# Will this change to a Trainium2 kernel pass its check?

The kernel runs 3 model parts in a row (llama1b, internvit, internlm) on the 8 cores of one Trainium2 chip. It is written with Tile and Bass and kept as a source tree under src/, which a build step joins into one file. The check builds it, runs it in the instruction-level simulator with the race detector on, and compares the outputs with a reference. The source before the change passes.

## The change

~~~diff
--- a/src/internlm/plan.py
+++ b/src/internlm/plan.py
@@ -1,7 +1,7 @@
 from src.internlm.config import D, HID, KD, KH
 PLAN = [
     ("m.w_gate0", 8 * HID, 2, "l.up1b", "m.up"), ("m.w_up0", 8 * HID, 2, "l.up1b", "m.up"), ("m.w_gate1", 8 * HID, 2, "l.down1", "m.up"),
-    ("m.w_up1", 8 * HID, 2, "l.down1", "m.up"), ("m.w_down", 2 * D * 2, 4, "m.up", "m.down"),
+    ("m.w_up1", 8 * HID, 2, "l.down1", "m.up"), ("m.w_down", 2 * D * 2, 4, "v.attn", "m.down"),
     ("m.h", 2048, 1, "v.up", "v.down"), ("m.junk", 2048, 1, "v.up", "v.down"), ("m.own", 8 * 32, 1, "v.up", "v.down"),
     ("m.all", 8 * 256, 1, "v.up", "v.down"), ("m.hT", KD * 192, 1, "v.down", "m.up"),
     ("m.g", 384, 4, "m.up", "m.up"), ("m.hidT", KH * 192, 1, "m.up", "m.down"),
--- a/src/llama1b/plan.py
+++ b/src/llama1b/plan.py
@@ -3,7 +3,7 @@
     ("l.w_q", KD * COLS * 2, 1, "load", "l.attn0"), ("l.w_k", KD * 128, 1, "load", "l.qkv"), ("l.w_kv", KD * 256, 1, "l.qkv", "l.attn0"), ("l.w_v", KD * 128, 1, "load", "l.qkv"),
     ("l.w_o", 2 * D * 2, 8, "load", "l.up0b"), ("l.w_gate0", 8 * HID, 2, "l.attn0", "l.up1"), ("l.w_up0", 8 * HID, 2, "l.attn1", "l.up1"),
     ("l.w_gate1", 8 * HID, 2, "l.up0", "l.up1b"), ("l.w_up1", 8 * HID, 2, "l.up0", "l.up1b"),
-    ("l.w_down", 2 * D * 2, 4, "l.down0", "v.attn"),
+    ("l.w_down", 2 * D * 2, 4, "l.down0", "l.down1"),
     ("l.x", D * 2, 3, "load", "load"), ("l.x1h", D * 2, 3, "load", "l.qkv"), ("l.junk", D * 2, 1, "load", "l.attn0"), ("l.g_raw", 32, 1, "load", "load"), ("l.g_a", 64, 1, "load", "l.qkv"), ("l.r", 64, 1, "load", "l.attn0"),
     ("l.xT0", KD * HALF * 2, 1, "load", "l.qkv"), ("l.xT1", KD * HALF * 2, 1, "load", "l.attn0"), ("l.diag", 512, 3, "load", "l.attn0"),
     ("l.trig", TILES * 64, 2, "load", "l.qkv"), ("l.trig4", TILES * 256, 2, "load", "l.qkv"), ("l.trigT", T * 2, 2, "load", "l.attn0"), ("l.trigR", HALF * 4, 4, "load", "l.attn0"),
@@ -11,9 +11,9 @@
     ("l.q", 2 * HALF * 2, 2, "l.qkv", "l.up0"), ("l.k", T * 4, 1, "l.qkv", "l.up0"), ("l.v", TILES * 128, 1, "l.qkv", "l.up0"),
     ("l.p", T * 2, 4, "l.attn0", "l.up0"), ("l.pT", T * 2, 3, "l.attn0", "l.up0"), ("l.stat", 32, 4, "l.attn0", "l.up0"), ("l.mix", 512, 2, "l.attn0", "l.up0"),
     ("l.mixT", 2 * HALF * 2, 2, "l.attn0", "l.up0"), ("l.mixO", 2 * (2 * HALF + 16), 2, "l.attn0", "l.up0b"), ("l.res", WIDE * 2, 2, "l.attn0", "l.up0b"),
-    ("l.x1", WIDE * 4, 2, "l.attn1", "v.up"), ("l.g_m", WIDE * 2, 2, "l.attn0", "l.up0b"), ("l.h", WIDE * 2, 1, "l.attn1", "l.up0b"), ("l.hT", KD * 48 * 2, 2, "l.attn1", "l.up0b"),
+    ("l.x1", WIDE * 4, 2, "l.attn1", "v.oproj"), ("l.g_m", WIDE * 2, 2, "l.attn0", "l.up0b"), ("l.h", WIDE * 2, 1, "l.attn1", "l.up0b"), ("l.hT", KD * 48 * 2, 2, "l.attn1", "l.up0b"),
     ("l.sq", WIDE, 1, "l.attn1", "l.up0b"), ("l.hA0", 4 * HALF * 2, 4, "l.attn1", "l.down0"), ("l.hA1", 4 * HALF * 2, 4, "l.up0b", "l.up1b"),
-    ("l.g", HALF * 4, 4, "l.up0", "l.up1b"), ("l.hid0", KH * HALF * 2, 1, "l.up0", "l.down1"), ("l.hid1", KH * HALF * 2, 1, "l.up1", "v.attn"),
-    ("l.send", 3 * WIDE, 4, "l.down0", "v.oproj"), ("l.recv", 3 * WIDE, 4, "l.down0", "v.up"), ("l.y0", WIDE * 2, 1, "l.up1", "end"), ("l.y1", WIDE * 2, 1, "v.oproj", "end"),
+    ("l.g", HALF * 4, 4, "l.up0", "l.up1b"), ("l.hid0", KH * HALF * 2, 1, "l.up0", "l.down1"), ("l.hid1", KH * HALF * 2, 1, "l.up1", "l.down1"),
+    ("l.send", 3 * WIDE, 4, "l.down0", "v.qkv"), ("l.recv", 3 * WIDE, 4, "l.down0", "v.oproj"), ("l.y0", WIDE * 2, 1, "l.up1", "end"), ("l.y1", WIDE * 2, 1, "v.oproj", "end"),
 ]
 
--- a/src/schedule.py
+++ b/src/schedule.py
@@ -113,11 +113,10 @@
         weave(down.share(k, s, 0, 1, 1, banks), v_norm.run(k, v, 1, s.y[0], "internvit_g_a", "internvit_b_a", (6, 7), x), 0.3)
     with opened(k, down.landing(k, s, 0, 1), 2) as x:
         down.send(x, s, 0, 1)
-    s.out.send([((1, 0), s.y[0], place(1, 0) * 64)])
-    s.out.store((0, 0), (1, 0))
-    down.section(k, s, 1, 1, (0,), banks)
-    with opened(k, down.landing(k, s, 1, 1, (0,))) as x:
-        down.send(x, s, 1, 1, (0,))
+    s.out.store((0, 0))
+    down.section(k, s, 1, 1, (0, 1), banks)
+    with opened(k, down.landing(k, s, 1, 1), 2) as x:
+        down.send(x, s, 1, 1)
     drain(v_qkv.run(k, v, 0, Banks(k.arena, "vqkv", 0, 4)))
     k.warm.run(7, 6)
     enter("v.qkv")
@@ -127,15 +126,18 @@
     enter, x0 = k.arena.enter, s.y[0]
     enter("v.attn")
     v_weights.rows(k, v, "v.rows_m", ("b_down", "ls_m"))
+    k.stream.after = v.last_flip
+    m_weights.down(k, m)
+    k.stream.after = None
     v_attend.start(k, v)
     v_oproj.start(k, v)
-    attention, rest = v_attend.run(k, v), down.share(k, s, 1, 1, 1, Banks(k.arena, "y", 7, 1))
+    attention, warm = v_attend.run(k, v), k.warm.steps(7)
     with opened(k, [v.mixA[0][:]]) as x:
-        weave_steps(attention, rest, 1.8, 10)
+        weave_steps(attention, warm, 1, 10)
         v_attend.send(x, v, 0)
     with opened(k, [v.mixA[1][:]]) as x:
-        weave_steps(attention, rest, 1.8, 6)
-        drain(attention, rest)
+        weave_steps(attention, warm, 2, 6)
+        drain(attention)
         v_attend.send(x, v, 1)
     enter("v.oproj")
     s.y.append(k.arena.get("l.y1", [P, WIDE], BF16))
@@ -144,10 +146,9 @@
         o = v_oproj.run(k, v, 1, x0, 6)
         advance(o, 9)
         drain(v_norm.run(k, v, 0, v.x1, "internvit_g_m", "internvit_b_m", (0, 1), x), o)
-    with opened(k, down.landing(k, s, 1, 1, (1,))) as x:
-        down.send(x, s, 1, 1, (1,))
-    down.total(k, s, 0, 1, Banks(k.arena, "total", 2, 2))
-    k.warm.run(2, 8)
+    for half in range(2):
+        down.total(k, s, half, 1, Banks(k.arena, "total", 2, 2))
+    k.warm.run(2, 6)
 def internvit_mlp(k, s, v, m):
     enter = k.arena.enter
     enter("v.up")
@@ -159,8 +160,7 @@
     with opened(k, [v.recv[:, 0:1, :]]) as x:
         drain(v_down.share(k, v, [1], banks))
         v_down.send(x, v, [1])
-    down.total(k, s, 1, 1, Banks(k.arena, "total", 6, 2))
-    k.warm.run(5, 4)
+    k.warm.run(7, 6)
     ups = v_up.run(k, v, 1, banks)
     with opened(k, m_norm.landing(k, m)) as x:
         v_down.total(k, v, [1], sums)
@@ -173,14 +173,10 @@
     m_norm.gain(k, m)
 def finish(k, s, v, m):
     y1, sums = collect.Collector(k, "y1", k.outs[1], (2, 3), 1024), Banks(k.arena, "sum", 4, 2)
-    rest = [((h, 1), s.y[1], place(h, 1) * 64) for h in range(2)]
+    rest = [((1, 0), s.y[0], place(1, 0) * 64), *(((h, 1), s.y[1], place(h, 1) * 64) for h in range(2))]
     s.out.send(rest)
     k.arena.enter("m.up")
     ups = m_up.run(k, m, Banks(k.arena, "mup", 0, 4))
-    advance(ups, 1)
-    k.stream.after = m.last_up
-    m_weights.down(k, m)
-    k.stream.after = None
     s.out.store(*(block for block, _, _ in rest))
     advance(ups, 110)
     v_down.total(k, v, [2], sums)
~~~

## Review

The diff moves the second half of the llama down exchange into one send and loads m.w_down in v.attn. Which calls stand before and after the changed lines, and which stages are entered between them?

~~~text
$ cat -n src/schedule.py | sed -n '75,150p'
75	        weights.up(k, s, 1, s.last_up)
76	        weave(ups, attention, 0.1, 0, 40)
77	        attend.send(x, s, 1)
78	    enter("l.up0b")
79	    with opened(k, oproj.landing(k, s, 1), 4) as x:
80	        advance(ups, 64)
81	        weave(ups, oproj.run(k, s, 1, x, 0), 0.6, 0, 70)
82	    enter("l.down0")
83	    weights.down(k, s)
84	    with opened(k, down.landing(k, s, 0, 0), 2) as x:
85	        drain(ups)
86	        down.section(k, s, 0, 0, (0, 1), Banks(k.arena, "y", 0, 4))
87	        down.send(x, s, 0, 0)
88	    enter("l.up1")
89	    v_weights.attention(k, v)
90	    s.y = [k.arena.get("l.y0", [P, WIDE], BF16)]
91	    up.start(k, s, 1)
92	    ups = up.run(k, s, 1, range(4), Banks(k.arena, "gu", 0, 4), 2)
93	    advance(ups, 64)
94	    with opened(k, v_norm.landing(k, v, 0, "A"), 2) as x:
95	        down.total(k, s, 0, 0, Banks(k.arena, "total", 6, 2))
96	        weave(ups, v_norm.run(k, v, 0, s.y[0], "internvit_g_a", "internvit_b_a", (6, 7), x), 0.1)
97	    s.out = collect.Collector(k, "y0", k.outs[0], (3, 3), WIDE)
98	    s.out.send([((0, 0), s.y[0], place(0, 0) * 64)])
99	    enter("l.up1b")
100	    m_weights.up(k, m, 0)
101	    up.section(k, s, 1, range(4, 8), Banks(k.arena, "gu", 0, 6), 3)
102	    enter("l.down1")
103	    v_weights.mlp(k, v)
104	    m_weights.up(k, m, 1)
105	    v_qkv.start(k, v)
106	    banks = Banks(k.arena, "y", 0, 4)
107	    with opened(k, down.landing(k, s, 1, 0), 2) as x:
108	        down.section(k, s, 1, 0, (0, 1), banks)
109	        down.send(x, s, 1, 0)
110	    down.section(k, s, 0, 1, (0,), banks)
111	    down.total(k, s, 1, 0, Banks(k.arena, "total", 4, 2))
112	    with opened(k, v_norm.landing(k, v, 1, "A"), 2) as x:
113	        weave(down.share(k, s, 0, 1, 1, banks), v_norm.run(k, v, 1, s.y[0], "internvit_g_a", "internvit_b_a", (6, 7), x), 0.3)
114	    with opened(k, down.landing(k, s, 0, 1), 2) as x:
115	        down.send(x, s, 0, 1)
116	    s.out.send([((1, 0), s.y[0], place(1, 0) * 64)])
117	    s.out.store((0, 0), (1, 0))
118	    down.section(k, s, 1, 1, (0,), banks)
119	    with opened(k, down.landing(k, s, 1, 1, (0,))) as x:
120	        down.send(x, s, 1, 1, (0,))
121	    drain(v_qkv.run(k, v, 0, Banks(k.arena, "vqkv", 0, 4)))
122	    k.warm.run(7, 6)
123	    enter("v.qkv")
124	    v_weights.rows(k, v, "v.rows_a", ("b_o", "ls_a"))
125	    drain(v_qkv.run(k, v, 1, Banks(k.arena, "vqkv", 0, 4)))
126	def internvit_attention(k, s, v, m):
127	    enter, x0 = k.arena.enter, s.y[0]
128	    enter("v.attn")
129	    v_weights.rows(k, v, "v.rows_m", ("b_down", "ls_m"))
130	    v_attend.start(k, v)
131	    v_oproj.start(k, v)
132	    attention, rest = v_attend.run(k, v), down.share(k, s, 1, 1, 1, Banks(k.arena, "y", 7, 1))
133	    with opened(k, [v.mixA[0][:]]) as x:
134	        weave_steps(attention, rest, 1.8, 10)
135	        v_attend.send(x, v, 0)
136	    with opened(k, [v.mixA[1][:]]) as x:
137	        weave_steps(attention, rest, 1.8, 6)
138	        drain(attention, rest)
139	        v_attend.send(x, v, 1)
140	    enter("v.oproj")
141	    s.y.append(k.arena.get("l.y1", [P, WIDE], BF16))
142	    with opened(k, v_norm.landing(k, v, 0, "B"), 2) as x:
143	        drain(v_oproj.run(k, v, 0, x0, 7))
144	        o = v_oproj.run(k, v, 1, x0, 6)
145	        advance(o, 9)
146	        drain(v_norm.run(k, v, 0, v.x1, "internvit_g_m", "internvit_b_m", (0, 1), x), o)
147	    with opened(k, down.landing(k, s, 1, 1, (1,))) as x:
148	        down.send(x, s, 1, 1, (1,))
149	    down.total(k, s, 0, 1, Banks(k.arena, "total", 2, 2))
150	    k.warm.run(2, 8)
~~~

Lines 106-125 showed two whole exchanges (1,0), (0,1) before (1,1), half of which was sent only after attention at lines 147-148; no stage is entered between lines 102 and 123. The hunks change calls of down.landing, down.send and down.total. Which tiles do they use?

~~~text
$ cat -n src/llama1b/down.py | sed -n '1,60p'
1	from src.common import owners, pipeline
2	from src.common.base import ALU, BF16, P
3	from src.common.matmul import chain, links
4	from src.llama1b.config import KH, WIDE, place
5	def landing(k, s, half, block, ns=(0, 1)):
6	    new = [k.arena.get("l.recv", [P, 3, 512], BF16) for _ in ns]
7	    s.recv.setdefault((half, block), []).extend(new)
8	    return [t[:] for t in new]
9	def products(s, half, block, j, n):
10	    at = block * WIDE + n * 512
11	    return [(s.hid[half][:, f, j * P : (j + 1) * P], s.w_down[f][:, at : at + 512]) for f in range(KH)]
12	def share(k, s, half, block, n, banks):
13	    send = s.send[half, block, n] = k.arena.get("l.send", [P, 3, 512], BF16)
14	    for j in range(3):
15	        ps = banks.get([P, 512])
16	        yield from links(k, ps[:], products(s, half, block, j, n))
17	        halve(k, send[:, j, :], ps[:], j % 2)
18	def section(k, s, half, block, ns, banks):
19	    engines, jobs = (k.nc.vector, k.nc.scalar), []
20	    for n in ns:
21	        send = s.send[half, block, n] = k.arena.get("l.send", [P, 3, 512], BF16)
22	        for j in range(3):
23	            lane = len(jobs) % 2
24	            step = lambda ps, dst=send[:, j, :], lane=lane: halve(k, dst, ps[0][:], lane)
25	            jobs.append(pipeline.Job([products(s, half, block, j, n)], [(engines[lane], step)], [send]))
26	    pipeline.run(k, f"down{half}{block}{ns[0]}", jobs, banks, 512, [s.hid[half], *s.w_down.pieces], lanes=2, depth=4)
27	def halve(k, dst, src, lane):
28	    if lane:
29	        return k.nc.scalar.mul(dst, src, 0.5)
30	    return k.nc.vector.tensor_scalar(out=dst, in0=src, scalar1=0.5, scalar2=None, op0=ALU.mult)
31	def send(x, s, half, block, ns=(0, 1)):
32	    for n in ns:
33	        x.scatter((s.recv[half, block][n][:], s.send[half, block, n][:], "R (S i) j f -> S (R i) j f"))
34	def total(k, s, half, block, banks):
35	    nc, at = k.nc, place(half, block) * owners.FOLD
36	    rows = slice(at, at + owners.FOLD)
37	    for n in range(2):
38	        ps, cols = banks.get([P, 512]), slice(n * 512, (n + 1) * 512)
39	        chain(k, ps[rows, :], ((k.consts.picker(j), s.recv[half, block][n][:, j, :]) for j in range(3)), at=at)
40	        nc.vector.tensor_tensor(out=s.y[block][rows, cols], in0=ps[rows, :], in1=s.x1[half][rows, cols], op=ALU.add)
~~~

The stage bounds of l.x1, l.send, l.recv, l.hid1, l.w_down and m.w_down change in the diff. How does src/common/arena.py place tiles, and what does it make a tile wait on when it takes bytes that another tile had?

~~~text
$ cat -n src/common/arena.py | sed -n '1,75p'
1	from random import Random
2	from src.common.base import F32, size_of
3	LIMIT = 207 * 1024
4	ALIGN = 64
5	BANK = 2048
6	def up(n):
7	    return -(-n // ALIGN) * ALIGN
8	def fit(rows, at):
9	    placed, where, out = [], {}, []
10	    for row in rows:
11	        name, size, copies, first, last = row
12	        total, a, b = up(size) * copies, at[first], at[last]
13	        offset = 0
14	        for lo, hi in sorted((o, o + n) for o, n, c, d in placed if not (d < a or b < c)):
15	            if offset + total <= lo:
16	                break
17	            offset = max(offset, hi)
18	        placed.append((offset, total, a, b))
19	        where[name] = (offset, up(size), copies)
20	        if offset + total > LIMIT:
21	            out.append(row)
22	    return where, out
23	def pack(rows, order):
24	    at, dice = {stage: i for i, stage in enumerate(order)}, Random(1)
25	    rows = sorted(rows, key=lambda r: -up(r[1]) * r[2])
26	    for _ in range(3000):
27	        where, out = fit(rows, at)
28	        if not out:
29	            return where
30	        row = dice.choice(out)
31	        n = rows.index(row)
32	        rows.insert(dice.randrange(max(n, 1)), rows.pop(n))
33	    live = {s: sum(up(r[1]) * r[2] for r in rows if at[r[3]] <= at[s] <= at[r[4]]) for s in order}
34	    raise AssertionError(f"the buffers do not fit; bytes live in each stage: {live}")
35	class Arena:
36	    def __init__(self, tc, stack, rows, order):
37	        self.where, self.order, self.now = pack(rows, order), order, 0
38	        self.life = {name: (order.index(first), order.index(last)) for name, _, _, first, last in rows}
39	        self.sbuf = stack.enter_context(tc.sbuf_pool(name="arena", bufs=1))
40	        self.psum = stack.enter_context(tc.psum_pool(name="banks", bufs=1))
41	        self.turn = {}
42	    def enter(self, stage):
43	        self.now = self.order.index(stage)
44	    def get(self, name, shape, dtype):
45	        first, last = self.life[name]
46	        assert first <= self.now <= last, f"{name} in stage {self.order[self.now]}"
47	        offset, size, copies = self.where[name]
48	        n = self.turn[name] = self.turn.get(name, -1) + 1
49	        free = size_of(dtype)
50	        for d in shape[1:]:
51	            free *= d
52	        assert free <= size, f"{name}: {free} > {size} bytes"
53	        return self.sbuf.tile(list(shape), dtype, offset=offset + n % copies * size, name=name.replace(".", "_"))
54	    def bank(self, first, shape, dtype=F32, name="bank"):
55	        return self.psum.tile(list(shape), dtype, offset=first * BANK, name=name)
56	class Banks:
57	    def __init__(self, arena, name, first, count, width=1):
58	        self.arena, self.name, self.width = arena, name, width
59	        self.starts, self.n = list(range(first, first + count, width)), 0
60	    def get(self, shape, dtype=F32):
61	        start = self.starts[self.n % len(self.starts)]
62	        self.n += 1
63	        return self.arena.bank(start, shape, dtype, self.name)
~~~

Arena.get at lines 44-53 checks the stage at allocation and takes offset plus turn modulo copies; l.send and l.recv keep 4 copies, and the waits are left to sbuf.tile. The diff sets k.stream.after to v.last_flip. What does src/common/stream.py do with after, and on which queue?

~~~text
$ cat -n src/common/stream.py | sed -n '1,60p'
1	from src.common import order
2	from src.common.base import BF16, P
3	RING = 20
4	class Stream:
5	    def __init__(self, tc):
6	        self.tc, self.n, self.after = tc, 0, None
7	        self.sems = [tc.alloc_semaphore(f"weights{i}") for i in range(RING)]
8	    def start(self, tile, src):
9	        sem, self.n = self.sems[self.n % RING], self.n + 1
10	        with self.tc.tile_critical(name=f"load{self.n}", done={(sem, 16): [tile]}) as section:
11	            self.tc.nc.sync.dma_start(out=tile[:], in_=src).then_inc(sem, 16)
12	        if self.after is not None:
13	            order.behind(self.tc, section, self.after)
14	class Weight:
15	    def __init__(self, pieces):
16	        self.pieces, self.step = pieces, pieces[0].shape[1]
17	    def __getitem__(self, f):
18	        return self.pieces[f // self.step][:, f % self.step]
19	def fetch(k, buffer, src, step):
20	    tiles, pieces = src.shape[0] // P, []
21	    for f in range(0, tiles, step):
22	        pieces.append(k.arena.get(buffer, [P, step, src.shape[1]], BF16))
23	        k.stream.start(pieces[-1], src[f * P : (f + step) * P, :].rearrange("(k p) f -> p k f", p=P))
24	    return Weight(pieces)
25	def halves(k, buffer, src, step, which):
26	    width = src.shape[1] // 2
27	    return fetch(k, f"{buffer}{which}", src[:, which * width : (which + 1) * width], step)
~~~

The diff sets k.stream.after to v.last_flip, drops its setting to m.last_up and weaves k.warm.steps with attention. Where in src/ is each set or read, and is v.last_flip set before v.attn?

~~~text
$ grep -rnE 'last_flip|last_up|stream\.|\.after\b|def steps|weave_steps|warm\.|w_down|after=' src
src/internvit/down.py:14:            yield from links(k, ps[:], ((s.hid[:, f, (j - 1) * P : j * P], s.w_down[f][:, cols]) for f in range(KH)))
src/internvit/down.py:22:            pairs = [(s.hid[:, f, (j - 1) * P : j * P], s.w_down[f][:, cols]) for f in range(KH)]
src/internvit/down.py:25:    pipeline.run(k, "v_down", jobs, banks, 512, [s.hid, *s.w_down.pieces], lanes=2, depth=4)
src/internvit/config.py:15:    "internvit_b_k": (EIGHT,), "internvit_b_v": (EIGHT,), "internvit_w_up": (None, EIGHT), "internvit_b_up": (EIGHT,), "internvit_w_down": (EIGHT, None),
src/internvit/plan.py:4:    ("v.w_o", 4 * D * 2, 2, "l.up1", "v.oproj"), ("v.w_up", KD * HID * 2, 1, "l.down1", "v.up"), ("v.w_down", KH * D * 2, 1, "l.down1", "v.down"),
src/internvit/weights.py:6:        setattr(s, name, stream.fetch(k, "v." + name, k.ins["internvit_" + name], step))
src/internvit/weights.py:8:    for name, step in (("w_up", KD), ("w_down", KH)):
src/internvit/weights.py:9:        setattr(s, name, stream.fetch(k, "v." + name, k.ins["internvit_" + name], step))
src/internvit/weights.py:13:        k.stream.start(row, k.ins["internvit_" + name][:].partition_broadcast(P))
src/internvit/qkv.py:29:        s.last_flip = flip(k, ps[:, t, :], vT[:, t * P : (t + 1) * P])
src/schedule.py:11:from src.common.order import advance, drain, weave, weave_steps
src/schedule.py:39:    k.warm.run(7, 10)
src/schedule.py:55:        weave_steps(attend.run(k, s, 0), rest, 3, 18)
src/schedule.py:72:        weave_steps(ups, attention, 0.1, 52)
src/schedule.py:73:        k.stream.after = s.last_up
src/schedule.py:75:        weights.up(k, s, 1, s.last_up)
src/schedule.py:122:    k.warm.run(7, 6)
src/schedule.py:134:        weave_steps(attention, rest, 1.8, 10)
src/schedule.py:137:        weave_steps(attention, rest, 1.8, 6)
src/schedule.py:150:    k.warm.run(2, 8)
src/schedule.py:163:    k.warm.run(5, 4)
src/schedule.py:181:    k.stream.after = m.last_up
src/schedule.py:183:    k.stream.after = None
src/internlm/down.py:18:            chain(k, ps[:], ((s.hidT[:, f, :], s.w_down[f][:, cols]) for f in range(KH)))
src/internlm/down.py:22:    k.warm.run(5, 8)
src/internlm/config.py:9:SHARDS = {"internlm_w_gate": (None, EIGHT), "internlm_w_up": (None, EIGHT), "internlm_w_down": (EIGHT, None)}
src/internlm/plan.py:4:    ("m.w_up1", 8 * HID, 2, "l.down1", "m.up"), ("m.w_down", 2 * D * 2, 4, "m.up", "m.down"),
src/internlm/up.py:10:                s.last_up = nc.tensor.matmul(ps[:, n, :N], lhsT=lhsT, rhs=s.hT[:, f, :], start=f == 0, stop=f == KD - 1)
src/internlm/weights.py:3:    s.w_gate.append(stream.halves(k, "m.w_gate", k.ins["internlm_w_gate"], 8, which))
src/internlm/weights.py:4:    s.w_up.append(stream.halves(k, "m.w_up", k.ins["internlm_w_up"], 8, which))
src/internlm/weights.py:6:    s.w_down = stream.fetch(k, "m.w_down", k.ins["internlm_w_down"], 2)
src/common/warm.py:8:    def steps(self, bank):
src/common/stream.py:6:        self.tc, self.n, self.after = tc, 0, None
src/common/stream.py:12:        if self.after is not None:
src/common/stream.py:13:            order.behind(self.tc, section, self.after)
src/common/stream.py:23:        k.stream.start(pieces[-1], src[f * P : (f + step) * P, :].rearrange("(k p) f -> p k f", p=P))
src/common/order.py:13:def weave_steps(main, side, rate, steps):
src/llama1b/down.py:11:    return [(s.hid[half][:, f, j * P : (j + 1) * P], s.w_down[f][:, at : at + 512]) for f in range(KH)]
src/llama1b/down.py:26:    pipeline.run(k, f"down{half}{block}{ns[0]}", jobs, banks, 512, [s.hid[half], *s.w_down.pieces], lanes=2, depth=4)
src/llama1b/config.py:17:    "llama1b_w_gate": (None, EIGHT), "llama1b_w_up": (None, EIGHT), "llama1b_w_down": (EIGHT, None),
(51 lines in all)
~~~

The printed lines show v.last_flip set at src/internvit/qkv.py:29, and Stream.start issuing DMAs on the sync engine over a ring of 20 semaphores, ordered behind after. How often does run set last_flip, and what do v_qkv.start and run read?

~~~text
$ cat -n src/internvit/qkv.py | sed -n '1,45p'
1	from src.common.base import ACT, ALU, BF16, F32, P
2	from src.common.flip import flip
3	from src.common.matmul import links
4	from src.internvit.config import COUNT, FIRST, GROUP_TILES, KD, N, TILES
5	from src.internvit.norm import tile
6	def start(k, s):
7	    arena = k.arena
8	    s.q, s.k, s.v = arena.get("v.q", [P, N], BF16), arena.get("v.k", [P, 2, N], BF16), arena.get("v.v", [P, TILES, P], BF16)
9	    for h in range(2):
10	        k.nc.gpsimd.memset(s.k[64 - 64 * h : 128 - 64 * h, h, :], 0.0)
11	    s.b_q = arena.get("v.bq", [P, 1], F32)
12	    k.nc.vector.tensor_scalar(out=s.b_q[:], in0=k.consts.vec("internvit_b_q"), scalar1=0.125, scalar2=None, op0=ALU.mult)
13	def run(k, s, group, banks):
14	    nc, first, count, vec = k.nc, FIRST[group], COUNT[group], k.consts.vec
15	    cols, every = slice(first, first + count), slice(0, P)
16	    vT = k.arena.get("v.vT", [P, count], BF16)
17	    for dsts, w, scale, bias in (
18	        ([(every, s.q[:, cols])], s.w_q, 0.125, s.b_q),
19	        ([(rows, s.k[rows, h, cols]) for h, rows in enumerate((slice(0, 64), slice(64, P)))], s.w_k, 1.0, vec("internvit_b_k")),
20	        ([(every, vT[:])], s.w_v, 1.0, vec("internvit_b_v")),
21	    ):
22	        ps = banks.get([P, count])
23	        yield from links(k, ps[:], ((w[f], tile(s, group, f)) for f in range(KD)))
24	        for rows, dst in dsts:
25	            nc.scalar.activation(out=dst, in_=ps[rows, :], func=ACT.Identity, scale=scale, bias=bias[rows, :])
26	    yield
27	    ps = banks.get([P, GROUP_TILES[group], P], BF16)
28	    for t in range(GROUP_TILES[group]):
29	        s.last_flip = flip(k, ps[:, t, :], vT[:, t * P : (t + 1) * P])
30	    nc.vector.tensor_copy(s.v[:, first // P : first // P + GROUP_TILES[group], :], ps[:])
~~~

Stream.start at line 13 calls order.behind, and the change uses weave_steps with k.warm.steps. What does behind order: issue only, or a wait across engines; and does weave_steps tolerate the warm generator?

~~~text
$ cat -n src/common/order.py | sed -n '1,50p'
1	from concourse import mybir
2	def behind(tc, later, earlier):
3	    info = mybir.DependencyInfo(mybir.DependencyClass.Sync, mybir.DependencyReason.DATA)
4	    bare = lambda x: x if isinstance(x, mybir.Instruction) else x.ins
5	    tc.add_manual_dep(bare(later), bare(earlier).name, info, reason="order by hand")
6	def drain(*stages):
7	    for stage in stages:
8	        for _ in stage:
9	            pass
10	def advance(stage, steps):
11	    for _ in range(steps):
12	        next(stage, None)
13	def weave_steps(main, side, rate, steps):
14	    due = 0.0
15	    for _ in range(steps):
16	        next(main, None)
17	        due += rate
18	        while due >= 1:
19	            due -= 1
20	            next(side, None)
21	def weave(main, side, rate, skip=0, steps=10**6):
22	    due = 0.0
23	    for n in range(steps):
24	        if next(main, main) is main:
25	            break
26	        due += rate if n >= skip else 0
27	        while due >= 1:
28	            due -= 1
29	            next(side, None)
30	    drain(side)
~~~

The grep showed src/common/warm.py:8 defining steps and several plan rows. Since arena placement depends on the rows, every plan row and the stage order matter. What do the rows and the stage order say?

~~~text
$ grep -rnE '^ *\("[a-z]+\.|^PLAN|STAGES|ORDER|"v\.attn"|def pack|Arena\(' src
src/internvit/plan.py:2:PLAN = [
src/internvit/plan.py:3:    ("v.w_q", KD * 256, 1, "l.up1", "v.qkv"), ("v.w_k", KD * 256, 1, "l.up1", "v.qkv"), ("v.w_v", KD * 256, 1, "l.up1", "v.qkv"),
src/internvit/plan.py:4:    ("v.w_o", 4 * D * 2, 2, "l.up1", "v.oproj"), ("v.w_up", KD * HID * 2, 1, "l.down1", "v.up"), ("v.w_down", KH * D * 2, 1, "l.down1", "v.down"),
src/internvit/plan.py:5:    ("v.rows_a", D * 2, 2, "v.qkv", "v.oproj"), ("v.rows_m", D * 2, 2, "v.attn", "m.up"), ("v.vT", 768, 2, "l.down1", "v.qkv"), ("v.t", 2048, 2, "v.up", "m.up"),
src/internvit/plan.py:6:    ("v.h", D * 2, 1, "l.up1", "v.up"), ("v.hT", KD * 96, 2, "l.up1", "v.up"), ("v.hA0", KD * 256, 2, "l.up1", "v.qkv"), ("v.hA1", KD * 384, 2, "l.up1", "v.qkv"), ("v.hB0", KD * 256, 2, "v.oproj", "v.up"), ("v.hB1", KD * 384, 2, "v.oproj", "v.up"),
src/internvit/plan.py:7:    ("v.bq", 8, 1, "l.down1", "v.qkv"), ("v.q", N * 2, 1, "l.down1", "v.attn"), ("v.k", N * 4, 1, "l.down1", "v.attn"), ("v.v", TILES * 256, 1, "l.down1", "v.attn"),
src/internvit/plan.py:8:    ("v.p", N * 2, 4, "v.attn", "v.attn"), ("v.pT", N * 2, 3, "v.attn", "v.attn"), ("v.stat", 32, 4, "v.attn", "v.attn"), ("v.mix", 256, 2, "v.attn", "v.attn"),
src/internvit/plan.py:9:    ("v.mixT", 8 * 128, 2, "v.attn", "v.oproj"), ("v.mixA", 8 * 128, 2, "v.attn", "v.oproj"),
src/internvit/plan.py:10:    ("v.x1", D * 4, 1, "v.attn", "m.up"), ("v.hid", KH * N * 2, 1, "v.up", "v.down"),
src/internvit/plan.py:11:    ("v.send", TILES * D * 2, 1, "v.up", "m.up"), ("v.recv", TILES * D * 2, 1, "v.up", "m.up"), ("v.y", D * 2, 1, "v.up", "end"),
src/schedule.py:28:ORDER = "load l.qkv l.attn0 l.attn1 l.up0 l.up0b l.down0 l.up1 l.up1b l.down1 v.qkv v.attn v.oproj v.up v.down m.up m.down end".split()
src/schedule.py:29:IN_ORDER = {mybir.EngineType.PE, mybir.EngineType.Activation, mybir.EngineType.DVE, mybir.EngineType.Pool, mybir.EngineType.SP}
src/schedule.py:128:    enter("v.attn")
src/schedule.py:196:        k.arena = Arena(tc, stack, consts.PLAN + plan.PLAN + v_plan.PLAN + m_plan.PLAN, ORDER)
src/schedule.py:197:        stack.enter_context(tc.manual_schedule(engines=IN_ORDER))
src/internlm/plan.py:2:PLAN = [
src/internlm/plan.py:3:    ("m.w_gate0", 8 * HID, 2, "l.up1b", "m.up"), ("m.w_up0", 8 * HID, 2, "l.up1b", "m.up"), ("m.w_gate1", 8 * HID, 2, "l.down1", "m.up"),
src/internlm/plan.py:4:    ("m.w_up1", 8 * HID, 2, "l.down1", "m.up"), ("m.w_down", 2 * D * 2, 4, "m.up", "m.down"),
src/internlm/plan.py:5:    ("m.h", 2048, 1, "v.up", "v.down"), ("m.junk", 2048, 1, "v.up", "v.down"), ("m.own", 8 * 32, 1, "v.up", "v.down"),
src/internlm/plan.py:6:    ("m.all", 8 * 256, 1, "v.up", "v.down"), ("m.hT", KD * 192, 1, "v.down", "m.up"),
src/internlm/plan.py:7:    ("m.g", 384, 4, "m.up", "m.up"), ("m.hidT", KH * 192, 1, "m.up", "m.down"),
src/internlm/plan.py:8:    ("m.send", D * 2, 1, "v.up", "m.down"), ("m.recv", 8 * 256, 2, "v.up", "m.down"), ("m.sum", 512, 1, "v.up", "m.down"),
src/internlm/plan.py:9:    ("m.x", 256, 1, "v.up", "m.down"), ("m.y", D * 2, 1, "v.up", "m.down"),
src/common/arena.py:23:def pack(rows, order):
src/common/consts.py:11:PLAN = [
src/common/consts.py:12:    ("c.ident", 256, 1, "load", "end"), ("c.mask", 256, 1, "load", "l.up0"), ("c.perm", 256, 1, "load", "l.attn0"), ("c.twice", 256, 2, "load", "l.attn0"), ("c.small", 64, 8, "load", "end"),
src/common/consts.py:13:    ("c.bn", 48, 2, "load", "end"), ("c.rows", 256, 1, "load", "l.attn0"), ("c.vecs", 4 * N_ROWS, 1, "load", "end"), ("c.identf", 512, 1, "load", "l.attn0"),
src/common/consts.py:14:    ("c.onesf", 512, 1, "load", "l.attn0"), ("c.pair", 512, 1, "load", "l.up0b"), ("c.pick", 2 * PICK, 1, "load", "end"), ("c.half", 32, 1, "load", "end"), ("c.row", 256, 1, "load", "end"), ("c.zeros", 1024, 1, "load", "end"),
src/llama1b/config.py:13:PART_ORDER = (0, 2, 1, 3)
src/llama1b/plan.py:2:PLAN = [
src/llama1b/plan.py:3:    ("l.w_q", KD * COLS * 2, 1, "load", "l.attn0"), ("l.w_k", KD * 128, 1, "load", "l.qkv"), ("l.w_kv", KD * 256, 1, "l.qkv", "l.attn0"), ("l.w_v", KD * 128, 1, "load", "l.qkv"),
src/llama1b/plan.py:4:    ("l.w_o", 2 * D * 2, 8, "load", "l.up0b"), ("l.w_gate0", 8 * HID, 2, "l.attn0", "l.up1"), ("l.w_up0", 8 * HID, 2, "l.attn1", "l.up1"),
src/llama1b/plan.py:5:    ("l.w_gate1", 8 * HID, 2, "l.up0", "l.up1b"), ("l.w_up1", 8 * HID, 2, "l.up0", "l.up1b"),
src/llama1b/plan.py:6:    ("l.w_down", 2 * D * 2, 4, "l.down0", "v.attn"),
src/llama1b/plan.py:7:    ("l.x", D * 2, 3, "load", "load"), ("l.x1h", D * 2, 3, "load", "l.qkv"), ("l.junk", D * 2, 1, "load", "l.attn0"), ("l.g_raw", 32, 1, "load", "load"), ("l.g_a", 64, 1, "load", "l.qkv"), ("l.r", 64, 1, "load", "l.attn0"),
src/llama1b/plan.py:8:    ("l.xT0", KD * HALF * 2, 1, "load", "l.qkv"), ("l.xT1", KD * HALF * 2, 1, "load", "l.attn0"), ("l.diag", 512, 3, "load", "l.attn0"),
src/llama1b/plan.py:9:    ("l.trig", TILES * 64, 2, "load", "l.qkv"), ("l.trig4", TILES * 256, 2, "load", "l.qkv"), ("l.trigT", T * 2, 2, "load", "l.attn0"), ("l.trigR", HALF * 4, 4, "load", "l.attn0"),
src/llama1b/plan.py:10:    ("l.qb", HALF * 2, 3, "l.qkv", "l.attn0"), ("l.rot", HALF * 4, 2, "l.qkv", "l.attn0"),
src/llama1b/plan.py:11:    ("l.q", 2 * HALF * 2, 2, "l.qkv", "l.up0"), ("l.k", T * 4, 1, "l.qkv", "l.up0"), ("l.v", TILES * 128, 1, "l.qkv", "l.up0"),
src/llama1b/plan.py:12:    ("l.p", T * 2, 4, "l.attn0", "l.up0"), ("l.pT", T * 2, 3, "l.attn0", "l.up0"), ("l.stat", 32, 4, "l.attn0", "l.up0"), ("l.mix", 512, 2, "l.attn0", "l.up0"),
(49 lines in all)
~~~

order.py shows that order.behind adds a Sync dependency, and qkv.py sets last_flip anew for each tile of a group. In the diff, l.x1 and l.recv leave v.up while m.w_down joins. What constants give the row sizes, and which files define opened, Collector, the warm-up, flip and pipeline.run?

~~~text
$ grep -rnE '^[A-Z][A-Z, _]* = [^{]*$|def (opened|flip|place|scatter|store)\b|class (Collector|Warm|Exchange)|pipeline.*import|^def run\(k, name' src
src/internvit/config.py:2:NAME = "internvit"
src/internvit/config.py:3:D = 1024
src/internvit/config.py:4:TILES = 5
src/internvit/config.py:5:N = TILES * 128
src/internvit/config.py:6:FIRST, COUNT, GROUP_TILES = (0, 256), (256, 384), (2, 3)
src/internvit/config.py:7:ROW, OWN = (16, 0), (32, 48)
src/internvit/config.py:8:KD = D // 128
src/internvit/config.py:9:HEADS = 2
src/internvit/config.py:10:HID = 512
src/internvit/config.py:11:KH = HID // 128
src/internvit/config.py:12:EPS = 1e-6
src/internvit/plan.py:2:PLAN = [
src/schedule.py:8:from src.common.pipeline import Pipelines
src/schedule.py:28:ORDER = "load l.qkv l.attn0 l.attn1 l.up0 l.up0b l.down0 l.up1 l.up1b l.down1 v.qkv v.attn v.oproj v.up v.down m.up m.down end".split()
src/internlm/config.py:2:NAME = "internlm"
src/internlm/config.py:3:N, D = 96, 2048
src/internlm/config.py:4:KD = D // 128
src/internlm/config.py:5:HID = 1024
src/internlm/config.py:6:KH = HID // 128
src/internlm/config.py:7:PART = 128
src/internlm/config.py:8:EPS = 1e-6
src/internlm/plan.py:2:PLAN = [
src/common/flip.py:2:def flip(k, out_psum, src, row=0):
src/common/owners.py:2:RUN = 16
src/common/owners.py:3:HALF_TILES = 3
src/common/owners.py:4:OWN = RUN * HALF_TILES
src/common/owners.py:5:FOLD = 64
src/common/warm.py:3:class Warmer:
src/common/base.py:3:ACT, ALU = mybir.ActivationFunctionType, mybir.AluOpType
src/common/base.py:4:X = mybir.AxisListType.X
src/common/base.py:5:P = 128
src/common/base.py:6:CORES = 8
src/common/base.py:7:GROUP = [list(range(CORES))]
src/common/base.py:8:EIGHT = ("core_a", "core_b", "hbm")
src/common/arena.py:3:LIMIT = 207 * 1024
src/common/arena.py:4:ALIGN = 64
src/common/arena.py:5:BANK = 2048
src/common/stream.py:3:RING = 20
src/common/consts.py:4:MASK = -(2.0**100)
src/common/consts.py:5:ROWS = [
(71 lines in all)
~~~

The diff also edits internvit_mlp and finish, moving the total of (1,1) out of v.up and changing the warm bank from 5 to 7 there. Which PSUM banks do the surrounding v_up, v_down and sum calls hold, and what does finish send and store?

~~~text
$ cat -n src/schedule.py | sed -n '147,206p'
147	    with opened(k, down.landing(k, s, 1, 1, (1,))) as x:
148	        down.send(x, s, 1, 1, (1,))
149	    down.total(k, s, 0, 1, Banks(k.arena, "total", 2, 2))
150	    k.warm.run(2, 8)
151	def internvit_mlp(k, s, v, m):
152	    enter = k.arena.enter
153	    enter("v.up")
154	    v.hid = k.arena.get("v.hid", [P, KH, N], BF16)
155	    v_down.start(k, v)
156	    banks, sums = Banks(k.arena, "up", 0, 4), Banks(k.arena, "sum", 4, 2)
157	    with opened(k, v_norm.landing(k, v, 1, "B"), 2) as x:
158	        weave(v_up.run(k, v, 0, banks), v_norm.run(k, v, 1, v.x1, "internvit_g_m", "internvit_b_m", (6, 7), x), 0.2)
159	    with opened(k, [v.recv[:, 0:1, :]]) as x:
160	        drain(v_down.share(k, v, [1], banks))
161	        v_down.send(x, v, [1])
162	    down.total(k, s, 1, 1, Banks(k.arena, "total", 6, 2))
163	    k.warm.run(5, 4)
164	    ups = v_up.run(k, v, 1, banks)
165	    with opened(k, m_norm.landing(k, m)) as x:
166	        v_down.total(k, v, [1], sums)
167	        weave(ups, m_norm.rows(k, m, v.y[:32, :], 6, x), 0.2)
168	    enter("v.down")
169	    with opened(k, [m_down.landing(k, m), v.recv[:, 1:5, :]], 2) as x:
170	        m_down.send_residual(x, m, v.y[16:32, :])
171	        v_down.section(k, v, [2, 3, 4, 5], banks)
172	        v_down.send(x, v, [2, 3, 4, 5])
173	    m_norm.gain(k, m)
174	def finish(k, s, v, m):
175	    y1, sums = collect.Collector(k, "y1", k.outs[1], (2, 3), 1024), Banks(k.arena, "sum", 4, 2)
176	    rest = [((h, 1), s.y[1], place(h, 1) * 64) for h in range(2)]
177	    s.out.send(rest)
178	    k.arena.enter("m.up")
179	    ups = m_up.run(k, m, Banks(k.arena, "mup", 0, 4))
180	    advance(ups, 1)
181	    k.stream.after = m.last_up
182	    m_weights.down(k, m)
183	    k.stream.after = None
184	    s.out.store(*(block for block, _, _ in rest))
185	    advance(ups, 110)
186	    v_down.total(k, v, [2], sums)
187	    v_down.total(k, v, [3, 4, 5], sums)
188	    y1.send([((0, 0), v.y, 16), ((1, 0), v.y, 64)])
189	    y1.store((0, 0), (1, 0))
190	    drain(ups)
191	    k.arena.enter("m.down")
192	    m_down.run(k, m)
193	def run(tc, ins, outs):
194	    with ExitStack() as stack:
195	        k = SimpleNamespace(tc=tc, nc=tc.nc, ins=ins, outs=outs, exchanges=0, rank=None, stream=Stream(tc), pipelines=Pipelines(tc))
196	        k.arena = Arena(tc, stack, consts.PLAN + plan.PLAN + v_plan.PLAN + m_plan.PLAN, ORDER)
197	        stack.enter_context(tc.manual_schedule(engines=IN_ORDER))
198	        s, v, m = SimpleNamespace(), SimpleNamespace(hA={}), SimpleNamespace(w_gate=[], w_up=[])
199	        llama_mlp(k, s, v, m, llama_attention(k, s))
200	        internvit_attention(k, s, v, m)
201	        internvit_mlp(k, s, v, m)
202	        finish(k, s, v, m)
~~~

Constants give 8 KB pieces for m.w_down. The 71-line grep was cut before opened and Collector. With a ring of 20, the four early loads likely reuse semaphores of l.w_down or v attention weights. In which order are those loaded, and where are semaphores made, waited on and cleared?

~~~text
$ grep -rnE 'for name, step in|for name in|wait_ge|alloc_semaphore|sem_clear|tile_critical|done=|def opened|k\.exchanges|class Collector|weights\.rows|^def (attention|mlp|up|down|rows)\(' src
src/internvit/weights.py:4:def attention(k, s):
src/internvit/weights.py:5:    for name, step in (("w_q", KD), ("w_k", KD), ("w_v", KD), ("w_o", 4)):
src/internvit/weights.py:7:def mlp(k, s):
src/internvit/weights.py:8:    for name, step in (("w_up", KD), ("w_down", KH)):
src/internvit/weights.py:10:def rows(k, s, buffer, names):
src/internvit/weights.py:11:    for name in names:
src/schedule.py:124:    v_weights.rows(k, v, "v.rows_a", ("b_o", "ls_a"))
src/schedule.py:129:    v_weights.rows(k, v, "v.rows_m", ("b_down", "ls_m"))
src/internlm/norm.py:9:def rows(k, s, y, bank, x):
src/internlm/weights.py:2:def up(k, s, which):
src/internlm/weights.py:5:def down(k, s):
src/common/arena.py:6:def up(n):
src/common/stream.py:7:        self.sems = [tc.alloc_semaphore(f"weights{i}") for i in range(RING)]
src/common/stream.py:10:        with self.tc.tile_critical(name=f"load{self.n}", done={(sem, 16): [tile]}) as section:
src/common/collect.py:20:class Collector:
src/common/exchange.py:17:def opened(k, dsts, sems=1):
src/common/exchange.py:18:    k.exchanges += 1
src/common/exchange.py:19:    with k.tc.collective(replica_groups=GROUP, shared_outs=dsts, sems=sems, stream=f"turn{k.exchanges % 2}") as handle:
src/common/pipeline.py:10:        self.sets = [[tc.alloc_semaphore(name(i, j)) for j in range(1 + lanes * STEPS)] for i in range(SETS)]
src/common/pipeline.py:32:    with k.tc.tile_critical(name=name, done=done):
src/common/pipeline.py:36:                nc.tensor.wait_ge(last[(n - depth) % lanes], through(n - depth, (n - depth) % lanes))
src/common/pipeline.py:43:                    engine.wait_ge(last[(n - temps) % lanes], through(n - temps, (n - temps) % lanes))
src/common/pipeline.py:44:                engine.wait_ge(*((pe, (n + 1) * chains) if i == 0 else (after[lane][i - 1], through(n, lane))))
src/build.py:189:    for name in ["src.main", *LOADED]:
src/build.py:193:    for name in order:
src/llama1b/rope.py:6:    for name in ("llama1b_cos", "llama1b_sin"):
src/llama1b/weights.py:13:def up(k, s, which, after):
src/llama1b/weights.py:17:def down(k, s):
~~~

The attention order is w_q, w_k, w_v, w_o, and opened alternates streams turn0 and turn1, so one removed exchange only shifts parity. The diff regroups y0 from sends of 1, 1, 2 and stores of 2, 2 to 1, 3 and 1, 3. How does Collector count those arrivals?

~~~text
$ cat -n src/common/collect.py | sed -n '1,75p'
1	from concourse import mybir
2	from concourse.replica_groups import get_dma_mask_from_physical, logical_to_physical_core_id
3	from src.common.base import BF16, CORES, GROUP
4	from src.common.owners import RUN
5	def route(base, rank):
6	    first = logical_to_physical_core_id(base)
7	    return get_dma_mask_from_physical(logical_to_physical_core_id(base + rank), first), first
8	def to_first(k, wholes, pieces):
9	    tc = k.tc
10	    with tc.collective(replica_groups=GROUP, shared_outs=wholes, sems=1, stream="out", alternate_barrier_sems=True) as handle:
11	        for arm in tc.SwitchCoreId([mybir.EngineType.Pool], n=128):
12	            rank = arm.logical % CORES
13	            base = arm.logical - rank
14	            mask, first = route(base, rank)
15	            for dst, src in pieces(rank):
16	                handle.remote_dma(dst, src, remote_sem=handle.sems[0], pid=first % CORES, routing_id=arm.pa.rid, dma_engine_mask=mask)
17	            if rank == 0:
18	                arrivals = sum(route(base, r)[0].bit_count() * len(pieces(r)) for r in range(CORES))
19	                handle.wait_inc(handle.sems[0], arrivals, acquire=wholes)
20	class Collector:
21	    def __init__(self, k, name, out, tiles, width):
22	        self.k, self.out, self.width, self.blocks, at = k, out, width, {}, 0
23	        for i, n in enumerate(tiles):
24	            for c in range(out.shape[1] // width):
25	                self.blocks[i, c] = k.nc.dram_tensor(f"{name}_{i}_{c}", [n * 128, width], BF16), at * 128
26	            at += n
27	    def send(self, parts):
28	        rows = lambda b: self.blocks[b][0].shape[0] // CORES
29	        view = lambda b, rank: self.blocks[b][0][:, :].rearrange("(j r i) f -> r j i f", r=CORES, i=RUN)[rank]
30	        to_first(self.k, [self.blocks[b][0][:, :] for b, _, _ in parts], lambda rank: [(view(b, rank), t[row : row + rows(b), :]) for b, t, row in parts])
31	    def store(self, *blocks):
32	        nc, k = self.k.nc, self.k
33	        if k.rank is None:
34	            k.rank = nc.sync.partition_id()
35	        for block in blocks:
36	            whole, row = self.blocks[block]
37	            dst = self.out[row : row + whole.shape[0], block[1] * self.width : (block[1] + 1) * self.width]
38	            nc.sync.dma_start(out=dst, in_=whole[:, :], cond=k.rank == 0)
~~~

Collector derives arrivals from the number of pieces at lines 13-19, so sends of 1 and 3 match stores of 1 and 3. Left open are the Arena packing, since the full search was not reproduced, and the exchange and pipeline internals, which were seen only in part. Does the check find any of these faulty?

## Verdict

1. The change sends llama block (1,1) whole in l.down1, totals it in v.oproj, sends y0 (1,0) later and loads m.w_down in v.attn behind v.last_flip.
2. Lifetimes: section (1,1) now ends l.w_down and l.hid1 in l.down1; both totals read l.recv and l.x1 in v.oproj, their new last stage. The four copies of l.recv alternate in pairs, and total(1,0) at line 111 precedes landing(1,1).
3. Weight semaphores weigh most. The ring has 20. Before the first m.w_down load stand rows_m 2, rows_a 2, m.up 4, v.mlp 2, m.up 4 and v.attention 5 (w_o in two pieces), together 19. The four loads therefore reuse the semaphores of the last l.w_down piece, v.w_q, v.w_k and v.w_v. Formerly m.last_up ordered them. Now the flip of group 1 does: qkv.py lines 17-29 put its three weight products before it on the tensor path. The w_o semaphores are not reached.
4. Collector counts arrivals from the pieces of each send, and y0 lives to end, so sends of 1 and 3 are sound.
5. v.up gains 32 KB and loses 8 KB of l.x1 and 12 KB of l.recv. The packing search was not reproduced, so it stays open, likely fitting.
6. One exchange fewer shifts the parity of turn0 and turn1, which still alternate. The exchange internals, pipeline semaphores and the unguarded rows loads stay open, likely harmless.

Forecast: passes.

## The check

~~~text
tile_stack_llama1b_internvit_internlm.py: 41 modules, 1339 lines
Relative error of output 0 in the simulator: 4.191e-03
Relative error of output 1 in the simulator: 5.224e-03
Relative error of output 2 in the simulator: 6.604e-03
1 passed
~~~

## What the pass rests on

The kernel passed, with relative errors of 4.191e-03 to 6.604e-03. The ring reuse behind v.last_flip is the candidate. How do the libraries describe a done semaphore of a tile_critical and its reuse?

~~~text
$ grep -rnE 'SemaphoreRace|done: |done=|reuse.*semaphore|semaphore.*reuse' lib/concourse
(library or docs, not printed)
~~~

Does check.log print the arena placement or anything about the weights semaphores that tells where m.w_down lies?

~~~text
$ grep -rnE 'm_w_down|weights[0-9]+|arena' check.log
4:INFO: coresim shared blob: 0.07GiB/core x 8 cores = 0.54GiB (poisoned at alloc) less 0.17GiB of inputs used in place; top mems: llama1b_w_o=0.01GiB, llama1b_w_up=0.00GiB, llama1b_w_gate=0.00GiB, llama1b_w_down=0.00GiB, internlm_w_up=0.00GiB, internlm_w_gate=0.00GiB, internlm_w_down=0.00GiB, out_0=0.00GiB; the run nee
~~~

The grep in lib/ pointed to tile_rust.pyi at lines 673 and 854; the grep of check.log gave no placement of m.w_down. Does tile_rust.pyi from line 850 on say who must order the reuse of a done semaphore?

~~~text
$ cat -n lib/concourse/tile_rust.pyi | sed -n '850,925p'
(library or docs, not printed)
~~~

That stub gives only the signature and does not show who orders a reuse of a done semaphore. Stream.start reuses a ring of 20, and the four m.w_down loads meet the semaphores of the last l.w_down piece and of v.w_q, v.w_k and v.w_v. Does dropping the dependency on v.last_flip expose that reuse?

Setting k.stream.after to v.last_flip makes the four m.w_down loads wait until the tensor engine has passed the v_qkv products. Without it, the sync engine issues them once the bytes they cover are free, so their increments are likely unordered with the tensor engine's waits on the earlier loads, and a wait could be met by the wrong increment. The kernel should fail with a semaphore race on a weights semaphore.

~~~diff
--- a/src/schedule.py
+++ b/src/schedule.py
@@ -126,7 +126,6 @@
     enter, x0 = k.arena.enter, s.y[0]
     enter("v.attn")
     v_weights.rows(k, v, "v.rows_m", ("b_down", "ls_m"))
-    k.stream.after = v.last_flip
     m_weights.down(k, m)
     k.stream.after = None
     v_attend.start(k, v)
~~~

The build should succeed and the run should end in a SemaphoreRace on one of the weights semaphores that the m.w_down loads share with v.w_q, v.w_k or v.w_v, unless the displaced bytes already order them.

~~~text
tile_stack_llama1b_internvit_internlm.py: 41 modules, 1338 lines
Relative error of output 0 in the simulator: 4.191e-03
Relative error of output 1 in the simulator: 5.224e-03
Relative error of output 2 in the simulator: 6.604e-03
1 passed
~~~

The kernel passed without the dependency, so v.last_flip is not what safety rests on. The four copies of l.recv now hold (0,1) and (1,1) together until v.oproj. What do the docs say of a tile that takes bytes of a tile still to be read later in program order?

~~~text
$ grep -rnE '[Ww]aiting for tile slot|tile slot|overlap.*(tile|offset)|offset=.*(release|wait)|released? (when|after|at|once)|last (use|reader|access)' docs
(library or docs, not printed)
~~~

The grep pointed to programming-models/02-tile.md line 48, where overlapping hand-placed tiles are said to get waits. Does that page say that a read of the older tile after the newer one was written deadlocks the build or reads foreign bytes?

~~~text
$ cat -n docs/trainium-docs/programming-models/02-tile.md | sed -n '46,52p'
(library or docs, not printed)
~~~

Line 48 says that a tile placed with offset= is first written only after the last use of the tiles written before it in the same place; the lines read name no deadlock. With 2 copies, landing(1,1) would take the bytes of landing(0,1), whose total is emitted in v.oproj. How does the kernel end with 2 copies of l.recv?

Four copies of l.recv keep the two tiles of block (0,1) apart from the two of (1,1) until both totals read them in v.oproj. Earlier pairs are totalled before the next landing reuses their slots (lines 95, 107, 111, 114). With 2 copies, the exchange of (1,1) in l.down1 must wait for the last use of the (0,1) tiles, which is down.total in v.oproj. The instructions leading to that total, such as the later exchanges of attention, likely stand behind this exchange in order, so the build should find a deadlock.

~~~diff
--- a/src/llama1b/plan.py
+++ b/src/llama1b/plan.py
@@ -14,6 +14,6 @@
     ("l.x1", WIDE * 4, 2, "l.attn1", "v.oproj"), ("l.g_m", WIDE * 2, 2, "l.attn0", "l.up0b"), ("l.h", WIDE * 2, 1, "l.attn1", "l.up0b"), ("l.hT", KD * 48 * 2, 2, "l.attn1", "l.up0b"),
     ("l.sq", WIDE, 1, "l.attn1", "l.up0b"), ("l.hA0", 4 * HALF * 2, 4, "l.attn1", "l.down0"), ("l.hA1", 4 * HALF * 2, 4, "l.up0b", "l.up1b"),
     ("l.g", HALF * 4, 4, "l.up0", "l.up1b"), ("l.hid0", KH * HALF * 2, 1, "l.up0", "l.down1"), ("l.hid1", KH * HALF * 2, 1, "l.up1", "l.down1"),
-    ("l.send", 3 * WIDE, 4, "l.down0", "v.qkv"), ("l.recv", 3 * WIDE, 4, "l.down0", "v.oproj"), ("l.y0", WIDE * 2, 1, "l.up1", "end"), ("l.y1", WIDE * 2, 1, "v.oproj", "end"),
+    ("l.send", 3 * WIDE, 4, "l.down0", "v.qkv"), ("l.recv", 3 * WIDE, 2, "l.down0", "v.oproj"), ("l.y0", WIDE * 2, 1, "l.up1", "end"), ("l.y1", WIDE * 2, 1, "v.oproj", "end"),
 ]
 
~~~

The build should stop with a deadlock from Tile's scheduler: the l_recv tiles of block (1,1) likely wait for a tile slot that the (0,1) tiles release only after down.total in v.oproj.

~~~text
tile_stack_llama1b_internvit_internlm.py: 41 modules, 1339 lines
E   concourse.bass_interp.DeadlockException: Deadlock detected!
E   Tile l_recv_2745 (needed by I-2747, InstRemoteDMABroadcastHostgenTriggerAnt from src/common/exchange.py:19) is waiting for a slot of tag 'offset=190464 bytes=3072 bufs=1 align_bytes=32' of pool 'arena' (bufs=1); all of that tag's slots are held by l_recv_2659.
E   Tile l_recv_2746 (needed by I-2747, InstRemoteDMABroadcastHostgenTriggerAnt from src/common/exchange.py:19) is waiting for a slot of tag 'offset=193536 bytes=3072 bufs=1 align_bytes=32' of pool 'arena' (bufs=1); all of that tag's slots are held by l_recv_2660.
E   Tile pT_3016 (needed by I-3017, InstMatmult from src/common/flip.py:4) is waiting for a slot of tag 'offset=10240 bytes=2048 bufs=1 align_bytes=32' of pool 'banks' (bufs=1); all of that tag's slots are held by pT_2981.
E   If the tiles on a line above must be live at the same time, raise bufs= for their tag or give some of them another tag.
E   If tiles on the same bytes must be live at the same time, give one of them other bytes, for example with offset= or a larger ring window.
Core 0 deadlocked waiting for tile slot l_recv_2745 (space=SB, bytes=393216, tag=Some("offset=190464 bytes=3072 bufs=1 align_bytes=32_arena_95")) in I-2747
Core 0 deadlocked waiting for tile slot l_recv_2746 (space=SB, bytes=393216, tag=Some("offset=193536 bytes=3072 bufs=1 align_bytes=32_arena_95")) in I-2747
Core 0 deadlocked waiting for tile slot pT_3016 (space=PSUM, bytes=262144, tag=Some("offset=10240 bytes=2048 bufs=1 align_bytes=32_banks_98")) in I-3017
(cores stuck: [0]; every core's waits and its program are in check.log)
1 failed
~~~

## Why

In src/llama1b/plan.py l.recv has four copies and Arena.get rotates through them, so the tiles of blocks (0,1) and (1,1) lie on separate bytes until down.total reads them in v.oproj. With two copies the build deadlocked in Tile's scheduler: l_recv_2745 and l_recv_2746 waited for slots held by l_recv_2659 and l_recv_2660. The runs do not isolate the packing, the collector or the exchange parity.

The first try slipped in taking v.last_flip as needed where the weights semaphores are reused: without it the kernel passed with the same errors. Stream.start lists its semaphore in done=; by 02-tile.md Tile then holds back an increment, unless it comes from another core, until the earlier section's count is reached.

To carry away: with landing(1,1) called before the total of (0,1), the kernel held with four l.recv copies and failed with two.

Read before the verdict: src/schedule.py:75-150, src/llama1b/down.py:1-60, src/common/arena.py:1-75, src/common/stream.py:1-60, src/internvit/qkv.py:1-45, src/common/order.py:1-50, src/schedule.py:147-206, src/common/collect.py:1-75.
